# Will this change to a Trainium2 kernel pass its check?

The kernel runs 3 model parts in a row (eva02, sana, gemma270) on the 8 cores of one Trainium2 chip. It is written with Tile and Bass and kept as a source tree under src/, which a build step joins into one file. The check builds it, runs it in the instruction-level simulator with the race detector on, and compares the outputs with a reference. The source before the change passes.

## The change

~~~diff
--- a/src/common/env.py
+++ b/src/common/env.py
@@ -4,13 +4,12 @@
 from src.common.rowbias import RowBias
 from src.common.stream import Stream
 from src.common.vectors import Vectors
-NORMS = ("e_a", "e_a2", "e_m", "e_h", "e_p", "s_a", "s_m")
+NORMS = ("e_a", "e_m", "e_h", "e_p", "s_a", "s_m")
 class Env:
     def __init__(self, tc, arena, ins):
         self.tc, self.arena, self.ins, self.nc = tc, arena, ins, tc.nc
         self.lanes, self.stream, self.consts = Lanes(tc), Stream(tc, arena), Consts(tc, arena)
         e, s, g = (lambda n: ins["eva02_" + n]), (lambda n: ins["sana_" + n]), (lambda n: ins["gemma270_" + n])
-        self.vec_n = Vectors(tc, arena, "vec_n", 3392, [("e_" + n, e(n)) for n in ("g_a", "b_a", "b_q", "b_k", "b_v")])
         self.vec_a = Vectors(tc, arena, "vec_a", 1856, [("e_" + n, e(n)) for n in ("g_m", "b_m", "g_hid", "b_hid")]
                              + [("g_" + n, g(n)) for n in ("g_a", "g_a2", "g_m", "g_m2", "g_qn", "g_kn")] + [("g_" + n, g(n)[0, :]) for n in ("cos", "sin")])
         self.vec_b = Vectors(tc, arena, "vec_b", 2624, [("s_" + n, s(n)) for n in ("g_a", "b_a", "g_m", "b_m", "b_q", "b_mup")], overlap=True)
--- a/src/common/exchange.py
+++ b/src/common/exchange.py
@@ -8,6 +8,13 @@
         self.tc, self.cc, self.sem = tc, cc, dict(zip(NAMES, cc.sems))
     def gather(self, name, out, in_, pattern="R p f -> S p R f", block=False):
         self._broadcast(name, out, in_, block, repeat=pattern)
+    def gathers(self, *transfers, pattern="R p f -> S p R f"):
+        for name, out, in_ in transfers:
+            inc = self.cc.remote_dma_broadcast_einops(out, in_, remote_sem=self.sem[name], local_sem=self.sem["sent"], repeat=pattern)
+            self.cc.wait_inc(self.sem[name], inc, acquire=[out])
+    def left(self, *sources):
+        total = len(sources) * self.tc.nc.gpsimd.remote_dma_broadcast_local_sem_inc
+        self.cc.wait_inc(self.sem["sent"], total, acquire_for_writing=list(sources), block_collective=True)
     def swap(self, name, out, in_, pattern="R P S F -> S P R F", block=False):
         self._broadcast(name, out, in_, block, rearrange=pattern)
     def _broadcast(self, name, out, in_, block, **how):
@@ -42,7 +49,7 @@
                     self.cc.wait_inc(self.sem[name], total, acquire=[out])
                 yield core
 def buffers(t):
-    return [t[n][:] for n in ("b0", "b1", "b2", "b3", "own", "h2T_par", "stat_par", "part_in", "hT_s_par", "every", "h2T_s_par", "part_s_in", "x_in", "x2_all", "parts")]
+    return [t[n][:] for n in ("g0", "g1", "g2", "g3", "own", "h2T_par", "stat_par", "part_in", "hT_s_par", "every", "h2T_s_par", "part_s_in", "x_in", "x2_all", "parts")]
 def opened(tc, t, rows):
     return tc.collective(replica_groups=GROUPS, shared_outs=buffers(t) + [r[:, :] for r in rows], sems=len(NAMES))
 
--- a/src/eva02/attention.py
+++ b/src/eva02/attention.py
@@ -1,50 +1,55 @@
+from src.common.warm import spin
 from src.eva02.mixing import Mixing
 from src.eva02.own_norm import biases, gains
 from src.eva02.pairs import Pairs
 from src.eva02.project import K, Q, V, Projections
 from src.eva02.scores import Maxima
-from src.eva02.tables import tables
+from src.eva02.tables import expand, tables
 BEHIND = {1: [(4, 1)], 2: [(5, 0)], 3: [(5, 1), (6, 0)], 4: [(6, 1)], 5: [(7, 0)], 6: [(7, 1)]}
 SCORES = {1: (0, 1), 9: (9, 10), 10: (), 11: (11, 12), 12: (), 13: (13, 14), 14: (), 16: ()}
 PRODUCTS = {9: (8, 9), 10: (), 11: (10, 11), 12: (), 13: (12, 13), 14: (), 15: (14, 15), 16: ()}
 def projections(env, s, t, pr, mx):
-    pr.by_tokens((K, 0))
+    spin(env.nc, s, env.arena, 7, env.consts.ones, t["m_row"][:, 0:512], 6, [])
     a, b = tables(env, s, t)
+    pr.read[6], pr.read[7] = b[0:1], b[1:2]
+    for q in range(2):
+        for i in (K, Q):
+            pr.part((i, 0), q)
     pr.scale((K, 0), a)
-    pr.finish((Q, 0))
-    pr.read[1], pr.read[3] = b[0:1], b[1:2]
+    pr.scale((Q, 0))
+    pr.part((K, 1), 0)
     pr.turn((K, 0))
-    pr.scale((Q, 0))
-    pr.matmuls((K, 1), range(4))
+    pr.part((Q, 1), 0)
     pr.turn((Q, 0))
-    pr.finish((K, 1), range(4, 8))
-    env.stream.lift("start", s, s.pe, pr.last)
-    mx.pairs.read = {0: pr.read[1], 2: a}
+    mx.pairs.read = {2: a, 0: pr.read[0] + pr.read[1]}
     for u in ((K, 0), (Q, 0)):
         s.pe.wait(*pr.turned[u])
     mx.unit(0, 0, 2)
-    pr.scale((K, 1), b)
-    pr.matmuls((V, 0), range(4))
+    pr.part((K, 1), 1)
     mx.unit(1, 0, 0)
-    pr.finish((V, 0), range(4, 8))
+    pr.part((Q, 1), 1)
+    env.stream.lift("start", s, s.pe, pr.last)
+    pr.scale((K, 1), b, s.pool)
+    pr.scale((Q, 1), (), s.pool)
+    mx.unit(2, 0, 2)
+    pr.part((V, 0), 0)
+    pr.part((V, 0), 1)
     pr.turn((K, 1))
-    mx.unit(2, 0, 2)
-    pr.matmuls((Q, 1), range(4))
     mx.unit(3, 0, 0)
-    pr.finish((Q, 1), range(4, 8))
+    pr.part((V, 1), 0)
     s.pe.wait(*pr.turned[K, 1])
     mx.unit(0, 1, 2)
-    pr.scale((Q, 1))
-    pr.matmuls((V, 1), range(4))
+    pr.part((V, 1), 1)
     mx.unit(1, 1, 0)
     pr.turn((Q, 1))
     mx.unit(2, 1, 2)
     pr.values(0, 6)
     mx.unit(3, 1, 0)
-    pr.finish((V, 1), range(4, 8))
+    mx.pairs.read[1] = pr.read[2]
     mx.pairs.read[3] = pr.read[6] + pr.read[7]
 def run(env, s, t):
     pairs = Pairs(s)
+    expand(env, s, t)
     pr = Projections(env, s, t, gains(env, s, t, biases(env, s, t)))
     mx, mix = Maxima(env, s, t, pairs), Mixing(env, s, t, pairs)
     projections(env, s, t, pr, mx)
@@ -84,6 +89,6 @@
     s.hold(s.act, s.act.n, t["recip"])
     s.reads(env.consts.half, env.consts.first)
     lanes += [(s.pe, end), (s.act, s.act.n - 1)]
-    names = ("expand", "a0", "a1", "a2", "a3", "b0", "b1", "b2", "b3", "w_gain", "bias", "bias16", "raw", "trig", "turn", "qk", "val", "probs", "m_row", "max_part", "max_neg")
+    names = ("angles", "expand", "g0", "g1", "g2", "g3", "w_gain", "gain", "gain16", "bias", "bias16", "b_qkv", "raw", "trig", "turn", "qk", "val", "probs", "m_row", "max_part", "max_neg")
     s.hold_all(lanes, *(t[n] for n in names))
 
--- a/src/eva02/layer.py
+++ b/src/eva02/layer.py
@@ -3,9 +3,11 @@
     section, g = env.lanes.section, lambda n: env.ins["eva02_" + n]
     with section("e_norm") as s:
         own_norm.run(env, s, t, g)
-    ex.to_partner(*((f"h{i}", t[f"b{i}"][:], t[f"a{i}"][:]) for i in range(4)))
+    pieces = [t[f"xT{i}"][:].rearrange("p k c -> p (k c)") for i in range(4)]
+    ex.gathers(*((f"h{i}", t[f"g{i}"][:], pieces[i]) for i in range(4)))
     with section("e_attention") as s:
         attention.run(env, s, t)
+    ex.left(*pieces)
     ex.swap("mix", t["own"][:], t["mix"][:])
     env.stream.settle()
     with section("e_out") as s:
--- a/src/eva02/loads.py
+++ b/src/eva02/loads.py
@@ -1,7 +1,7 @@
 from src.common.stream import Load, by_rows
 from src.eva02.config import CHUNK, chunk
 def loads(g):
-    qkv = [part for i, n in enumerate(("w_q", "w_k", "w_v")) for part in by_rows(g(n), 0, 8, lambda v, i=i: v[:, i], step=8)]
+    qkv = [(lambda v, i=i: v[:, i], g(n)[:, :].rearrange("(p k) c -> p k c", k=8)) for i, n in enumerate(("w_q", "w_k", "w_v"))]
     out = [Load((3, 8, 128), qkv)]
     for a, b in ((0, 3), (3, 6), (6, 8)):
         out.append(Load((b - a, 1024), by_rows(g("w_o"), a, b)))
--- a/src/eva02/mixing.py
+++ b/src/eva02/mixing.py
@@ -1,4 +1,3 @@
-import concourse.bass as bass
 from src.common.ops import FN, MULT
 from src.eva02.config import SCALE, half
 ROWS = [slice(0, 64), slice(64, 128)]
@@ -6,7 +5,6 @@
 class Mixing:
     def __init__(self, env, s, t, pairs):
         self.s, self.t, self.nc, self.ar, self.c, self.pairs = s, t, env.nc, env.arena, env.consts, pairs
-        self.odd = env.nc.vector.partition_id() % 2
         self.at, self.exps, self.p_read, self.rec_read = {}, {}, {}, []
     def dots(self, n, pair=None):
         ch, r = divmod(n, 8)
@@ -52,9 +50,8 @@
             s.dve.wait(s.pe, ready)
             a = s.dve.sig(nc.vector.reciprocal(out=rec[:], in_=o[:, 512:1024]))
             s.dve.wait(s.dve, a)
-        odd = self.odd if ch == 0 else 1 - self.odd
-        out = t["mix"][:].rearrange("p (s two) c -> p two s c", two=2)[:, bass.ds(odd, 1)]
-        n = s.dve.sig(nc.vector.tensor_tensor(out=out, in0=o[:, 0:512].rearrange("p (o s c) -> p o s c", o=1, s=4), in1=rec[:].rearrange("p (o s c) -> p o s c", o=1, s=4), op=MULT))
+        by = lambda ap: ap.rearrange("p (s c) -> p s c", s=8)
+        n = s.dve.sig(nc.vector.tensor_tensor(out=t["mix"][:, :, ch * 64:ch * 64 + 64], in0=by(o[:, 0:512]), in1=by(rec[:]), op=MULT))
         self.rec_read = [(s.dve, n)]
         s.hold(s.dve, n, o, t["mix"], rec)
 
--- a/src/eva02/mlp_in.py
+++ b/src/eva02/mlp_in.py
@@ -7,7 +7,6 @@
 def open_residual(env, s, t):
     nc, ar, c = env.nc, env.arena, env.consts
     env.rows.wait(s)
-    s.pe.wait_dma(env.sem("x_own"), 16)
     env.vec_a.transpose(s, c.ident, 0, 3)
     env.vec_b.transpose(s, c.ident, 0, 2, lane=s.act)
     for cols, bank in OUT_PARTS:
--- a/src/eva02/own_norm.py
+++ b/src/eva02/own_norm.py
@@ -1,94 +1,82 @@
-import concourse.bass as bass
 from src.common.linear import accumulate
 from src.common.norm import RowNorm
 from src.common.ops import ADD, MULT
 from src.common.warm import spin
 from src.eva02.config import EPS, half
-from src.eva02.tables import expand
+SMALL = 5
 def loads(env, s, t, g):
     nc, c = env.nc, env.consts
-    x = lambda q, i: q.dma_start(out=t["x4"][:, i], in_=g("x")[i * 128:i * 128 + 128, :]).then_inc(env.sem(f"x{i}"), 16)
-    for i in range(4):
-        x((nc.sync, nc.scalar)[i % 2], i)
+    for i, queue in enumerate((nc.sync, nc.scalar)):
+        queue.dma_start(out=t["x_own"][:, half(i)], in_=g("x")[:, half(i)]).then_inc(env.sem(f"x{i}"), 16)
+    env.stream.pump(s, 1)
     c.load(nc.scalar)
+    small = lambda dst, src: nc.scalar.dma_start(out=dst, in_=src).then_inc(env.sem("small"), 16)
+    small(t["bias16"][:], g("b_a")[:].rearrange("(p k) -> p k", k=8))
+    small(t["gain16"][:], g("g_a")[:].rearrange("(p k) -> p k", k=8))
+    for i, n in enumerate("qkv"):
+        small(t["b_qkv"][:, i:i + 1], g(f"b_{n}")[:].unsqueeze(1))
     nc.scalar.preload_act_table_set("abs_reciprocal_sqrt_and_small")
-    env.vec_n.load(s, nc.scalar, False)
-    env.stream.pump(s, 1)
-    pid = nc.sync.partition_id()
     for i, n in enumerate(("cos", "sin")):
-        for part in range(2):
-            first = pid % 2 * 512 if part == 0 else 512 - pid % 2 * 512
-            src = g(n)[bass.ds(first, 512), :].rearrange("(t p) c -> p t c", p=128)
-            nc.sync.dma_start(out=t["angles"][:, i, part * 4:part * 4 + 4], in_=src).then_inc(env.sem(f"angles{i}"), 16)
-    nc.sync.dma_start(out=t["x_own"][:], in_=g("x")[bass.ds(pid // 2 * 128, 128), :]).then_inc(env.sem("x_own"), 16)
+        for u in range(2):
+            src = g(n)[u * 512:u * 512 + 512, :].rearrange("(m t) c -> t m c", t=64)
+            nc.sync.dma_start(out=t["angles"][u * 64:u * 64 + 64, i], in_=src).then_inc(env.sem(f"angles{i}"), 16)
     env.vec_a.load(s, nc.sync, True)
     env.rows.load(nc.sync)
     env.vec_b.load(s, nc.sync, False)
 def run(env, s, t, g):
-    nc, ar, c = env.nc, env.arena, env.consts
+    nc, ar, c, xh = env.nc, env.arena, env.consts, t["xh"]
+    zero = s.pool.sig(nc.gpsimd.memset(t["m_row"][:], 0.0))
+    s.hold(s.pool, s.pool.sig(nc.gpsimd.memset(t["parts"][:], 0.0)), t["parts"])
     loads(env, s, t, g)
     c.start(s)
-    norms, xh_read = {}, {}
-    def statistics(i):
-        norms[i] = RowNorm(env, s, ("e_a", "e_a2")[i % 2], EPS)
+    s.pe.wait(s.dve, s.dve.n)
+    spin(nc, s, ar, 6, c.ones, t["m_row"][:, 0:512], 8, [(s.pool, zero)])
+    norm = RowNorm(env, s, "e_a", EPS)
+    for i in range(2):
         s.dve.wait_dma(env.sem(f"x{i}"), 16)
-        for h in range(2):
-            norms[i].chunk(t["x4"][:, i, half(h)])
-        norms[i].finish()
-    def turn(i):
-        xh = t["xh"][:, i % 2]
-        if i > 1:
-            s.dve.wait(s.pe, xh_read[i - 2])
-        s.pe.wait(*norms[i].apply(xh, t["x4"][:, i]))
-        for k in range(8):
-            v = nc.tensor.transpose(ar.bank16(i)[:, k * 128:k * 128 + 128], xh[:, k * 128:k * 128 + 128], c.ident)
-        xh_read[i] = s.pe.sig(v)
-        s.act.wait(s.pe, xh_read[i])
-        a = s.act.sig(nc.scalar.copy(t[f"a{i}"][:].rearrange("p k c -> p (k c)"), ar.bank16(i)))
-        s.hold(s.act, a, t[f"a{i}"], *([ar.pairs[i // 2]] if i % 2 else []))
-    s.pool.sig(nc.gpsimd.memset(t["m_row"][:], 0.0))
-    s.hold(s.pool, s.pool.sig(nc.gpsimd.memset(t["parts"][:], 0.0)), t["parts"])
-    expand(env, s, t)
-    statistics(0)
-    statistics(1)
+        norm.chunk(t["x_own"][:, half(i)])
+    norm.finish()
     ready = c.cast(s)
     s.pe.wait(s.dve, ready)
-    warm = lambda n: spin(nc, s, ar, 6, c.ident, c.half[:].rearrange("p a b -> p (a b)"), n, [])
-    turn(0)
-    warm(4)
-    statistics(2)
-    turn(1)
-    env.vec_n.transpose(s, c.ident, ready, 7, lane=s.act)
-    warm(4)
-    statistics(3)
-    turn(2)
-    warm(2)
-    turn(3)
-    s.hold(s.act, env.vec_n.ready, ar.pairs[3])
+    s.pe.wait(*norm.apply(xh[:], t["x_own"][:]))
+    tiles = xh[:].rearrange("t (p k) -> t k p", k=8)
+    for q, lane in enumerate((s.dve, s.act)):
+        ps = ar.bank16(q)[:, 0:512].rearrange("p (k c) -> p k c", k=4)
+        for k in range(4):
+            v = nc.tensor.transpose(ps[:, k], tiles[:, 4 * q + k], c.ident)
+        lane.wait(s.pe, s.pe.sig(v))
+        for h in range(2):
+            dst, src = t[f"xT{2 * h + q}"], ps[:, :, h * 64:h * 64 + 64]
+            n = lane.sig(nc.scalar.copy(dst[:], src) if lane is s.act else nc.vector.tensor_copy(dst[:], src))
+            s.hold(lane, n, dst)
+        s.hold(lane, n, ar.pairs[0])
+    s.hold(s.pe, s.pe.n, ar.pairs[3])
     nc.scalar.preload_act_table_set("natural_log_exp_and_others")
-    s.uses(t["m_row"], t["x4"], t["xh"], t["x_own"], env.rows.tile, t["angles"])
+    s.uses(t["m_row"], t["x_own"], xh, env.rows.tile)
 def biases(env, s, t):
-    nc, ar, v, w = env.nc, env.arena, env.vec_n, env.stream.peek(0)
-    b16 = s.dve.sig(nc.vector.tensor_copy(t["bias16"][:], v.cols[:, 8:16]))
+    nc, ar, w = env.nc, env.arena, env.stream.peek(0)
     load, _ = env.stream.take(s)
-    s.pe.wait(s.dve, b16)
+    s.pe.wait_dma(env.sem("small"), 16 * SMALL)
     for i in range(3):
-        x = accumulate(nc, s, ar.bank(6)[:, i:i + 1], [(w[:, i, k, :], t["bias16"][:, k:k + 1]) for k in range(8)])
+        x = accumulate(nc, s, ar.bank(2)[:, i:i + 1], [(w[:, i, k, :], t["bias16"][:, k:k + 1]) for k in range(8)])
     p = s.pe.sig(x)
     def add():
         s.dve.wait(s.pe, p)
-        s.act.wait(s.dve, s.dve.sig(nc.vector.tensor_tensor(out=t["bias"][:], in0=ar.bank(6)[:, 0:3], in1=v.cols[:, 16:19], op=ADD)))
+        n = s.dve.sig(nc.vector.tensor_tensor(out=t["bias"][:], in0=ar.bank(2)[:, 0:3], in1=t["b_qkv"][:], op=ADD))
+        s.act.wait(s.dve, n)
+        return n
     return load, p, add
 def gains(env, s, t, bias):
-    nc, v, w, (load, p, add) = env.nc, env.vec_n, env.stream.peek(0), bias
+    nc, w, (load, p, add) = env.nc, env.stream.peek(0), bias
+    s.dve.wait_dma(env.sem("small"), 16 * SMALL)
+    s.dve.wait(s.dve, s.dve.sig(nc.vector.tensor_copy(t["gain"][:], t["gain16"][:])))
     s.dve.wait_dma(*env.stream.landed(0))
     counts = []
     for k in range(8):
-        counts.append(s.dve.sig(nc.vector.tensor_scalar(out=t["w_gain"][:, :, k, :], in0=w[:, :, k, :], scalar1=v.cols[:, k:k + 1], scalar2=None, op0=MULT)))
+        counts.append(s.dve.sig(nc.vector.tensor_scalar(out=t["w_gain"][:, :, k, :], in0=w[:, :, k, :], scalar1=t["gain"][:, k:k + 1], scalar2=None, op0=MULT)))
         if k == 4:
-            add()
+            added = add()
     env.stream.give(s, load, p)
     s.hold(s.dve, counts[-1], env.stream.slot(load))
-    s.reads(v.cols)
-    return counts
+    return counts, added
 
--- a/src/eva02/plan.py
+++ b/src/eva02/plan.py
@@ -4,8 +4,7 @@
     "expand": ([128, 2, 8, 64], BF16, "work", 4096),
     "angles": ([128, 2, 8, 32], BF16, "work", 8192),
     "raw": ([128, 3, 1024], BF16, "work", 9216),
-    "x4": ([128, 4, 1024], BF16, "work", 15360),
-    "xh": ([128, 2, 1024], BF16, "work", 9216),
+    "xh": ([128, 1024], BF16, "work", 9216),
     "w_gain": ([128, 3, 8, 128], BF16, "work", 23552),
     "turn": ([128, 2, 2, 512], BF16, "work", 15360),
     "probs": ([128, 6, 2, 512], BF16, "work", 23552),
@@ -14,6 +13,9 @@
     "xh_m": ([128, 1024], BF16, "work", 37888),
     "bias": ([128, 3], F32, "work", 44032),
     "bias16": ([128, 8], BF16, "work", 44064),
+    "gain16": ([128, 8], BF16, "work", 44096),
+    "gain": ([128, 8], F32, "work", 44128),
+    "b_qkv": ([128, 3], BF16, "work", 44160),
     "x2": ([128, 1024], F32, "work", 0),
     "h2T": ([128, 8, 128], BF16, "land", 17664),
     "gate_b": ([128, 448], F32, "work", 4096),
@@ -39,5 +41,6 @@
     "max_neg": ([128, 2, 8], BF16, "cache", 28800),
     "b_gu": ([128, 2, 1344], BF16, "cache", 28928),
 }
-PLAN |= {f"{h}{i}": ([128, 8, 128], BF16, "cache", 8192 * n + 2048 * i) for n, h in enumerate("ab") for i in range(4)}
+PLAN |= {f"xT{i}": ([128, 4, 64], BF16, "work", 44224 + 512 * i) for i in range(4)}
+PLAN |= {f"g{i}": ([128, 8, 256], BF16, "cache", 4096 * i) for i in range(4)}
 
--- a/src/eva02/project.py
+++ b/src/eva02/project.py
@@ -1,33 +1,24 @@
 from src.common.ops import FN, MULT
 from src.eva02.config import half
 Q, K, V = 0, 1, 2
-BANK = {(K, 0): 0, (K, 1): 1, (Q, 0): 2, (V, 0): 3, (Q, 1): 2, (V, 1): 3}
+BANK = {(K, 0): 0, (Q, 0): 1, (K, 1): 2, (Q, 1): 3, (V, 0): 2, (V, 1): 3}
 TURN = {(K, 0): 6, (Q, 0): 7, (K, 1): 6, (Q, 1): 7}
 class Projections:
-    def __init__(self, env, s, t, gained):
-        self.env, self.s, self.t, self.gained = env, s, t, gained
+    def __init__(self, env, s, t, ready):
+        self.env, self.s, self.t, (self.gained, added) = env, s, t, ready
         self.nc, self.ar, self.c = env.nc, env.arena, env.consts
-        self.raw, self.scaled, self.rotated, self.turned, self.read = {}, {}, {}, {}, {}
+        self.raw, self.scaled, self.rotated, self.turned, self.read = {}, {}, {}, {}, {2: [(s.dve, added)]}
         self.w = t["w_gain"]
-    def _matmul(self, u, k, j, start, stop):
-        out = self.ar.bank(BANK[u])[:, j * 128:j * 128 + 128]
-        return self.nc.tensor.matmul(out, self.w[:, u[0], k, :], self.t[f"{'ab'[u[1]]}{j}"][:, k, :], start=start, stop=stop)
-    def matmuls(self, u, ks):
-        if ks[0] == 0:
-            for w in self.read.get(BANK[u], ()):
-                self.s.pe.wait(*w)
-        for k in ks:
-            for j in range(4):
-                v = self._matmul(u, k, j, k == 0 and j == 0, k == 7 and j == 3)
-        return v
-    def finish(self, u, ks=range(8)):
-        self._raw(u, self.matmuls(u, ks))
-    def by_tokens(self, u):
-        for j in range(4):
-            for k in range(8):
-                self.s.pe.wait(self.s.dve, self.gained[k])
-                v = self._matmul(u, k, j, j == 0 and k == 0, j == 3 and k == 7)
-        self._raw(u, v)
+    def part(self, u, q):
+        s, piece = self.s, self.t[f"g{2 * u[1] + q}"][:].rearrange("p r (k c) -> p r k c", k=4)
+        for w in self.read.get(BANK[u], ()) if q == 0 else ():
+            s.pe.wait(*w)
+        out = self.ar.bank(BANK[u]).rearrange("p (r c) -> p r c", r=8)
+        for k in range(4):
+            s.pe.wait(s.dve, self.gained[4 * q + k])
+            v = self.nc.tensor.matmul(out, self.w[:, u[0], 4 * q + k, :], piece[:, :, k], start=q == 0 and k == 0, stop=q == 1 and k == 3)
+        if q == 1:
+            self._raw(u, v)
     def _raw(self, u, last):
         nc, s, (i, ch) = self.nc, self.s, u
         self.last = s.pe.sig(last)
@@ -35,20 +26,21 @@
         out = self.t["raw"][:, i, half(ch)]
         self.raw[u] = s.act.sig(nc.scalar.activation(out=out, in_=self.ar.bank(BANK[u]), func=FN.Identity, bias=self.t["bias"][:, i:i + 1], scale=1.0))
         self.read[BANK[u]] = [(s.act, self.raw[u])]
-    def scale(self, u, ready=()):
-        nc, s, t, (i, ch), b = self.nc, self.s, self.t, u, len(self.scaled) % 2
+    def scale(self, u, ready=(), lane=None):
+        s, t, (i, ch), b = self.s, self.t, u, len(self.scaled) % 2
+        lane = lane or s.dve
         for x in ready:
-            s.dve.wait(*x)
-        s.dve.wait(s.act, self.raw[u])
+            lane.wait(*x)
+        lane.wait(s.act, self.raw[u])
         if b in self.rotated:
-            s.dve.wait(s.pe, self.rotated[b])
+            lane.wait(s.pe, self.rotated[b])
         raw = t["raw"][:, i, half(ch)].unsqueeze(1).to_broadcast([128, 2, 512])
-        self.scaled[u] = b, s.dve.sig(nc.vector.tensor_tensor(out=t["turn"][:, b], in0=raw, in1=t["trig"][:, :, half(ch)], op=MULT))
+        self.scaled[u] = b, lane, lane.sig(lane.eng.tensor_tensor(out=t["turn"][:, b], in0=raw, in1=t["trig"][:, :, half(ch)], op=MULT))
     def turn(self, u):
-        nc, s, (i, ch), bank, (b, ready) = self.nc, self.s, u, TURN[u], self.scaled[u]
+        nc, s, (i, ch), bank, (b, *ready) = self.nc, self.s, u, TURN[u], self.scaled[u]
         for w in self.read.get(bank, ()):
             s.pe.wait(*w)
-        s.pe.wait(s.dve, ready)
+        s.pe.wait(*ready)
         for j, m in enumerate((self.c.ident, self.c.rot)):
             v = nc.tensor.matmul(self.ar.bank(bank), m, self.t["turn"][:, b, j], start=j == 0, stop=j == 1)
         self.rotated[b] = s.pe.sig(v)
--- a/src/eva02/tables.py
+++ b/src/eva02/tables.py
@@ -5,20 +5,18 @@
         s.pool.wait_dma(env.sem(f"angles{i}"), 32)
         out = t["expand"][:, i].rearrange("p t (j two) -> p t j two", two=2)
         env.expanded.append(s.pool.sig(nc.gpsimd.tensor_copy(out, t["angles"][:, i].unsqueeze(3).to_broadcast([128, 8, 32, 2]))))
-    s.hold(s.pool, env.expanded[1], t["expand"])
-BANKS = ((4, 5), (1, 3))
+BANKS = ((4, 5), (6, 7))
 def tables(env, s, t):
-    nc, ar, c, out = env.nc, env.arena, env.consts, []
-    for ch in range(2):
-        got = []
-        for i, lane in enumerate((s.dve, s.act)):
+    nc, ar, c, out = env.nc, env.arena, env.consts, [[], []]
+    for i, lane in enumerate((s.dve, s.act)):
+        s.pe.wait(s.pool, env.expanded[i])
+        for ch in range(2):
             ps = ar.bank16(BANKS[ch][i])[:, 0:512]
             for k in range(4):
                 for h in range(2):
-                    v = nc.tensor.transpose(ps[h * 64:h * 64 + 64, k * 128:k * 128 + 128], t["expand"][:, i, 4 * ch + k, :], c.ident)
+                    v = nc.tensor.transpose(ps[h * 64:h * 64 + 64, k * 128:k * 128 + 128], t["expand"][:, i, 2 * k + ch, :], c.ident)
             lane.wait(s.pe, s.pe.sig(v))
             dst = t["trig"][:, i, half(ch)]
-            got.append((lane, lane.sig(nc.scalar.copy(dst, ps) if lane is s.act else nc.vector.tensor_copy(dst, ps))))
-        out.append(got)
+            out[ch].append((lane, lane.sig(nc.scalar.copy(dst, ps) if lane is s.act else nc.vector.tensor_copy(dst, ps))))
     return out
 
--- a/src/main.py
+++ b/src/main.py
@@ -4,7 +4,7 @@
 from src.common.env import Env
 ALL, PAIR = ("core_a", "core_b", "hbm"), "hbm"
 def input_shard_spec():
-    spec = {"eva02_x": (PAIR, None), "gemma270_w_down": (ALL, None)}
+    spec = {"eva02_x": (("hbm", "core_a", "core_b"), None), "gemma270_w_down": (ALL, None)}
     spec |= {f"eva02_w_{n}": (None, ALL) for n in "qkv"} | {f"eva02_b_{n}": (ALL,) for n in "qkv"}
     spec |= {n: (None, PAIR) for n in ("eva02_w_gate", "eva02_w_up", "sana_w_k", "sana_w_v", "sana_w_mup")}
     spec |= {n: (PAIR, None) for n in ("eva02_w_down", "sana_w_mdown")}
~~~

## Review

The change gathers normed pieces from all cores into g0 to g3, replaces the partner copies and adds small tiles in the work region. First question: what regions, offsets and sizes does src/eva02/plan.py give to the tiles that the change places or moves?

~~~text
$ cat -n src/eva02/plan.py | sed -n '1,60p'
1	from src.common.ops import BF16, F32
2	PLAN = {
3	    "trig": ([128, 2, 1024], BF16, "work", 0),
4	    "expand": ([128, 2, 8, 64], BF16, "work", 4096),
5	    "angles": ([128, 2, 8, 32], BF16, "work", 8192),
6	    "raw": ([128, 3, 1024], BF16, "work", 9216),
7	    "x4": ([128, 4, 1024], BF16, "work", 15360),
8	    "xh": ([128, 2, 1024], BF16, "work", 9216),
9	    "w_gain": ([128, 3, 8, 128], BF16, "work", 23552),
10	    "turn": ([128, 2, 2, 512], BF16, "work", 15360),
11	    "probs": ([128, 6, 2, 512], BF16, "work", 23552),
12	    "recip": ([128, 512], F32, "work", 35840),
13	    "x_own": ([128, 1024], BF16, "work", 39936),
14	    "xh_m": ([128, 1024], BF16, "work", 37888),
15	    "bias": ([128, 3], F32, "work", 44032),
16	    "bias16": ([128, 8], BF16, "work", 44064),
17	    "x2": ([128, 1024], F32, "work", 0),
18	    "h2T": ([128, 8, 128], BF16, "land", 17664),
19	    "gate_b": ([128, 448], F32, "work", 4096),
20	    "silu": ([128, 3, 448], BF16, "work", 6144),
21	    "b_kv": ([128, 2, 576], BF16, "work", 30720),
22	    "b_md": ([128, 1152], BF16, "work", 33024),
23	    "up_b": ([128, 448], F32, "work", 27520),
24	    "hid": ([128, 2, 1344], BF16, "work", 8832),
25	    "hidT": ([128, 2, 11, 128], BF16, "work", 14208),
26	    "y": ([128, 1152], BF16, "work", 19840),
27	    "part_out": ([128, 1024], BF16, "work", 37888),
28	    "stat": ([128, 2, 24], F32, "consts", 5952),
29	    "stat_all": ([128, 2, 2, 24], F32, "consts", 6144),
30	    "own": ([128, 8, 128], BF16, "land", 0),
31	    "h2T_par": ([128, 8, 128], BF16, "land", 2048),
32	    "part_in": ([128, 1024], BF16, "land", 4096),
33	    "stat_par": ([128, 2, 24], F32, "land", 6144),
34	    "val": ([128, 8, 128], BF16, "cache", 18432),
35	    "qk": ([128, 2, 1024], BF16, "cache", 20480),
36	    "m_row": ([128, 1024], BF16, "cache", 24576),
37	    "mix": ([128, 8, 128], BF16, "cache", 26624),
38	    "max_part": ([128, 8, 2, 2], F32, "cache", 28672),
39	    "max_neg": ([128, 2, 8], BF16, "cache", 28800),
40	    "b_gu": ([128, 2, 1344], BF16, "cache", 28928),
41	}
42	PLAN |= {f"{h}{i}": ([128, 8, 128], BF16, "cache", 8192 * n + 2048 * i) for n, h in enumerate("ab") for i in range(4)}
~~~

The plan places xh and raw both from work byte 9216, angles at 8192, and the new xT tiles start at work byte 44224, with g0 at cache byte 0. Which lines in src/ define the regions work, cache, land and consts, and their sizes?

~~~text
$ grep -rnE '"(work|cache|land|consts)"|alloc|REGION|region' src
src/sana/plan.py:3:    "xh_s": ([128, 1152], BF16, "work", 0),
src/sana/plan.py:4:    "state": ([128, 165], BF16, "work", 2304),
src/sana/plan.py:5:    "rden": ([128, 3, 12], F32, "work", 2912),
src/sana/plan.py:6:    "hT_s": ([128, 9, 128], BF16, "work", 4096),
src/sana/plan.py:7:    "kk": ([128, 2, 576], BF16, "work", 6400),
src/sana/plan.py:8:    "vv": ([128, 2, 18, 33], BF16, "work", 8704),
src/sana/plan.py:9:    "mix_s": ([128, 1152], BF16, "work", 11104),
src/sana/plan.py:10:    "mixT": ([128, 9, 128], BF16, "work", 13408),
src/sana/plan.py:11:    "bd": ([128, 9, 132], BF16, "work", 15712),
src/sana/plan.py:12:    "qT": ([128, 9, 128], BF16, "work", 22144),
src/sana/plan.py:13:    "x3": ([128, 1152], F32, "work", 26752),
src/sana/plan.py:14:    "hidT_s": ([128, 2, 12, 128], BF16, "work", 31360),
src/sana/plan.py:15:    "h2T_s": ([128, 9, 128], BF16, "work", 37888),
src/sana/plan.py:16:    "part_s": ([128, 1152], BF16, "work", 11104),
src/sana/plan.py:17:    "y1": ([128, 1152], BF16, "work", 22144),
src/sana/plan.py:18:    "every": ([128, 8, 165], BF16, "land", 6336),
src/sana/plan.py:19:    "hT_s_par": ([128, 9, 128], BF16, "land", 8992),
src/sana/plan.py:20:    "h2T_s_par": ([128, 9, 128], BF16, "land", 11296),
src/sana/plan.py:21:    "part_s_in": ([128, 1152], BF16, "land", 13600),
src/common/rowbias.py:10:    def __init__(self, tc, arena, name, region, at, width, entries):
src/common/rowbias.py:12:        self.tile = arena.place(name, [128, width], BF16, region, at)
src/common/rowbias.py:13:        self.landed = tc.alloc_semaphore(name)
src/common/norm.py:3:    p = lambda n, w, o: arena.place(f"{name}_{n}", [128, w], F32, "consts", at + o)
src/common/arena.py:4:SIZES = {"consts": 6784, "rows": 4480, "cache": 34816, "land": 19744, "work": 46272, "ring": SLOTS * SLOT}
src/common/arena.py:5:REGIONS, TOTAL = {}, 0
src/common/arena.py:7:    REGIONS[_name] = (TOTAL, _size)
src/common/arena.py:14:    def place(self, name, shape, dtype, region, at):
src/common/arena.py:18:        start, length = REGIONS[region]
src/common/arena.py:19:        assert at % 32 == 0 and at + size <= length, (name, region, at, size, length)
src/common/arena.py:20:        return self.nc.alloc_sbuf_tensor_at(name, shape, dtype, offset=self.base + start + at)
src/common/stream.py:8:        self.filled = [tc.alloc_semaphore(f"filled{i}") for i in range(SLOTS)]
src/common/lanes.py:43:        self.sets = [[tc.alloc_semaphore(f"{e}{i}") for e in ("pe", "act", "dve", "pool")] for i in range(2)]
src/common/consts.py:13:        self.full = arena.place("tables_f", [128, 2, 128], F32, "consts", 0)
src/common/consts.py:14:        self.half = arena.place("tables_b", [128, 3, 128], BF16, "consts", 1024)
src/common/consts.py:15:        self.small = arena.place("small", [128, 8], F32, "consts", 1792)
src/common/consts.py:17:        self.first = arena.place("first_rows", [128, 128], BF16, "consts", 6528)
src/common/consts.py:19:        self.landed = tc.alloc_semaphore("tables")
src/common/vectors.py:9:        self.rows = arena.place(name + "_rows", [128, 128], BF16, "consts", at + 512)
src/common/vectors.py:10:        self.cols = arena.place(name + "_cols", [128, 128], F32, "consts", at)
src/common/vectors.py:11:        self.landed, self.total = tc.alloc_semaphore(name), 0
(83 lines in all)
~~~

SIZES in src/common/arena.py gives work 46272 bytes, and xT3 ends at 44224+4*512, which is 46272, so it just fits. Next, src/common/exchange.py, which holds the transfers: which semaphores and counts do to_partner, _broadcast and swap use, and who waits on sent at present?

~~~text
$ cat -n src/common/exchange.py | sed -n '1,47p'
1	from concourse import mybir
2	from concourse.replica_groups import get_cc_xor_peer_info
3	from src.common.ops import GROUPS
4	NAMES = ("h0", "h1", "h2", "h3", "mix", "h_mlp", "stats", "part", "h_s", "states", "h2_s", "part_s", "tokens", "x2", "parts", "y0", "y1", "sent")
5	PAIR_INC = 16
6	class Exchange:
7	    def __init__(self, tc, cc):
8	        self.tc, self.cc, self.sem = tc, cc, dict(zip(NAMES, cc.sems))
9	    def gather(self, name, out, in_, pattern="R p f -> S p R f", block=False):
10	        self._broadcast(name, out, in_, block, repeat=pattern)
11	    def swap(self, name, out, in_, pattern="R P S F -> S P R F", block=False):
12	        self._broadcast(name, out, in_, block, rearrange=pattern)
13	    def _broadcast(self, name, out, in_, block, **how):
14	        inc = self.cc.remote_dma_broadcast_einops(out, in_, remote_sem=self.sem[name], local_sem=self.sem["sent"], **how)
15	        self.cc.wait_inc(self.sem["sent"], self.tc.nc.gpsimd.remote_dma_broadcast_local_sem_inc, acquire_for_writing=[in_], block_collective=True)
16	        self.cc.wait_inc(self.sem[name], inc, acquire=[out], block_collective=block)
17	    def _arms(self):
18	        for arm in self.tc.SwitchCoreId([mybir.EngineType.Pool]):
19	            core = arm.logical % 128
20	            yield core % 8, lambda x, arm=arm, core=core: get_cc_xor_peer_info(core, x, node_id_4=arm.node_id_4)
21	    def _send(self, name, out, in_, peer, **how):
22	        self.cc.remote_dma(out, in_, remote_sem=self.sem[name], pid=peer.peer_pid, routing_id=peer.peer_routing_id, dma_engine_mask=peer.peer_dma_mask, **how)
23	    def to_partner(self, *transfers):
24	        for _, route in self._arms():
25	            peer = route(1)
26	            for name, out, in_ in transfers:
27	                self._send(name, out, in_, peer, local_sem=self.sem["sent"])
28	            total = len(transfers) * bin(peer.peer_dma_mask).count("1")
29	            self.cc.wait_inc(self.sem["sent"], total, acquire_for_writing=[x[2] for x in transfers], block_collective=True)
30	        for name, out, _ in transfers:
31	            self.cc.wait_inc(self.sem[name], PAIR_INC, acquire=[out])
32	    def to_first(self, name, slot, in_):
33	        for rank, route in self._arms():
34	            if rank:
35	                self._send(name, slot(rank), in_, route(rank))
36	    def on_first(self, name, out, announce=True):
37	        for rank, route in self._arms():
38	            if rank == 0:
39	                core = route.__defaults__[1]
40	                total = sum(bin(get_cc_xor_peer_info(core + r, r).peer_dma_mask).count("1") for r in range(1, 8))
41	                if announce:
42	                    self.cc.wait_inc(self.sem[name], total, acquire=[out])
43	                yield core
44	def buffers(t):
45	    return [t[n][:] for n in ("b0", "b1", "b2", "b3", "own", "h2T_par", "stat_par", "part_in", "hT_s_par", "every", "h2T_s_par", "part_s_in", "x_in", "x2_all", "parts")]
46	def opened(tc, t, rows):
47	    return tc.collective(replica_groups=GROUPS, shared_outs=buffers(t) + [r[:, :] for r in rows], sems=len(NAMES))
~~~

_broadcast waits on sent before the arrival count. How do the lanes in src/common/lanes.py count, wait, hold and hand over tiles between sections?

~~~text
$ cat -n src/common/lanes.py | sed -n '1,52p'
1	from contextlib import contextmanager
2	class Lane:
3	    def __init__(self, eng, sem):
4	        self.eng, self.sem, self.n, self.seen = eng, sem, 0, {}
5	    def sig(self, inst):
6	        inst.then_inc(self.sem, 1)
7	        self.n += 1
8	        return self.n
9	    def wait(self, other, n):
10	        if n > self.seen.get(id(other), 0):
11	            self.seen[id(other)] = n
12	            self.eng.wait_ge(other.sem, n)
13	    def wait_dma(self, sem, n):
14	        self.eng.wait_ge(sem, n)
15	class Section:
16	    def __init__(self, nc, sems):
17	        self.pe, self.act, self.dve, self.pool = (
18	            Lane(e, s) for e, s in zip((nc.tensor, nc.scalar, nc.vector, nc.gpsimd), sems)
19	        )
20	        self.done, self.all, self.read, self.late, self.norm_read = {}, [], [], [], {}
21	    def hold(self, lane, n, *tensors):
22	        self.done.setdefault((lane.sem, n), []).extend(t[:] for t in tensors)
23	    def hold_all(self, waits, *tensors):
24	        for w in waits:
25	            self.hold(*w, *tensors)
26	    def uses(self, *tensors):
27	        self.all.extend(tensors)
28	    def reads(self, *tensors):
29	        self.read.extend(tensors)
30	    def close(self):
31	        first = max(self.pe.n - 1, 1)
32	        for tensor, given in self.late:
33	            if not given():
34	                self.hold(self.pe, first, tensor)
35	        self.hold(self.dve, 1, *self.read)
36	        lanes = [x for x in (self.pe, self.act, self.dve, self.pool) if x.n]
37	        for x in lanes:
38	            self.hold(x, x.n, *self.all)
39	        return self.done
40	class Lanes:
41	    def __init__(self, tc):
42	        self.tc = tc
43	        self.sets = [[tc.alloc_semaphore(f"{e}{i}") for e in ("pe", "act", "dve", "pool")] for i in range(2)]
44	        self.turn = 0
45	    @contextmanager
46	    def section(self, name):
47	        s = Section(self.tc.nc, self.sets[self.turn])
48	        self.turn ^= 1
49	        done = {}
50	        with self.tc.tile_critical(name=name, done=done):
51	            yield s
52	            done.update(s.close())
~~~

Sections alternate two semaphore sets. Hazards: angles, gain16 and b_qkv filled in e_norm but undeclared there, sent counts, banks 2 and 3, pool lane release. In which order does src/eva02/attention.py run its section?

~~~text
$ cat -n src/eva02/attention.py | sed -n '1,80p'
1	from src.eva02.mixing import Mixing
2	from src.eva02.own_norm import biases, gains
3	from src.eva02.pairs import Pairs
4	from src.eva02.project import K, Q, V, Projections
5	from src.eva02.scores import Maxima
6	from src.eva02.tables import tables
7	BEHIND = {1: [(4, 1)], 2: [(5, 0)], 3: [(5, 1), (6, 0)], 4: [(6, 1)], 5: [(7, 0)], 6: [(7, 1)]}
8	SCORES = {1: (0, 1), 9: (9, 10), 10: (), 11: (11, 12), 12: (), 13: (13, 14), 14: (), 16: ()}
9	PRODUCTS = {9: (8, 9), 10: (), 11: (10, 11), 12: (), 13: (12, 13), 14: (), 15: (14, 15), 16: ()}
10	def projections(env, s, t, pr, mx):
11	    pr.by_tokens((K, 0))
12	    a, b = tables(env, s, t)
13	    pr.scale((K, 0), a)
14	    pr.finish((Q, 0))
15	    pr.read[1], pr.read[3] = b[0:1], b[1:2]
16	    pr.turn((K, 0))
17	    pr.scale((Q, 0))
18	    pr.matmuls((K, 1), range(4))
19	    pr.turn((Q, 0))
20	    pr.finish((K, 1), range(4, 8))
21	    env.stream.lift("start", s, s.pe, pr.last)
22	    mx.pairs.read = {0: pr.read[1], 2: a}
23	    for u in ((K, 0), (Q, 0)):
24	        s.pe.wait(*pr.turned[u])
25	    mx.unit(0, 0, 2)
26	    pr.scale((K, 1), b)
27	    pr.matmuls((V, 0), range(4))
28	    mx.unit(1, 0, 0)
29	    pr.finish((V, 0), range(4, 8))
30	    pr.turn((K, 1))
31	    mx.unit(2, 0, 2)
32	    pr.matmuls((Q, 1), range(4))
33	    mx.unit(3, 0, 0)
34	    pr.finish((Q, 1), range(4, 8))
35	    s.pe.wait(*pr.turned[K, 1])
36	    mx.unit(0, 1, 2)
37	    pr.scale((Q, 1))
38	    pr.matmuls((V, 1), range(4))
39	    mx.unit(1, 1, 0)
40	    pr.turn((Q, 1))
41	    mx.unit(2, 1, 2)
42	    pr.values(0, 6)
43	    mx.unit(3, 1, 0)
44	    pr.finish((V, 1), range(4, 8))
45	    mx.pairs.read[3] = pr.read[6] + pr.read[7]
46	def run(env, s, t):
47	    pairs = Pairs(s)
48	    pr = Projections(env, s, t, gains(env, s, t, biases(env, s, t)))
49	    mx, mix = Maxima(env, s, t, pairs), Mixing(env, s, t, pairs)
50	    projections(env, s, t, pr, mx)
51	    mx.prepare(0)
52	    mix.dots(0, 2)
53	    ahead = pairs.free(3)
54	    s.pe.wait(*pr.turned[Q, 1])
55	    p = mx.scores(4, 0, ahead)
56	    pr.values(1, 3)
57	    rows = mx.rows(0, 1)
58	    pairs.read[1] = rows + pr.read[3]
59	    mix.dots(1, 0)
60	    mx.reduce(4, 0, ahead, p)
61	    pairs.rotate((1, 0, 3))
62	    for n in range(1, 17):
63	        if n in (1, 8):
64	            if n == 8:
65	                mix.dots(n)
66	            for w in rows:
67	                s.pe.wait(*w)
68	        for m in SCORES.get(n, (n,)):
69	            mix.scores(m)
70	        for i, half in BEHIND.get(n, ()):
71	            pair = pairs.take()
72	            mx.reduce(i, half, pair, mx.scores(i, half, pair))
73	        if n == 7:
74	            mx.prepare(1)
75	            rows, lanes = mx.rows(1, 3), [(s.dve, s.dve.n)]
76	            pairs.rotate((0, 1) if mix.at[7] == 1 else (1, 0))
77	        for m in PRODUCTS.get(n, (n - 1,)):
78	            end = mix.products(m, 2 + m // 8)
79	        if n == 8:
80	            mix.divide(0, 2, end, on_act=False)
~~~

The change trims the uses of e_norm, and angles goes from them. What do turn and values in src/eva02/project.py wait for, and which banks do they write?

~~~text
$ cat -n src/eva02/project.py | sed -n '1,69p'
1	from src.common.ops import FN, MULT
2	from src.eva02.config import half
3	Q, K, V = 0, 1, 2
4	BANK = {(K, 0): 0, (K, 1): 1, (Q, 0): 2, (V, 0): 3, (Q, 1): 2, (V, 1): 3}
5	TURN = {(K, 0): 6, (Q, 0): 7, (K, 1): 6, (Q, 1): 7}
6	class Projections:
7	    def __init__(self, env, s, t, gained):
8	        self.env, self.s, self.t, self.gained = env, s, t, gained
9	        self.nc, self.ar, self.c = env.nc, env.arena, env.consts
10	        self.raw, self.scaled, self.rotated, self.turned, self.read = {}, {}, {}, {}, {}
11	        self.w = t["w_gain"]
12	    def _matmul(self, u, k, j, start, stop):
13	        out = self.ar.bank(BANK[u])[:, j * 128:j * 128 + 128]
14	        return self.nc.tensor.matmul(out, self.w[:, u[0], k, :], self.t[f"{'ab'[u[1]]}{j}"][:, k, :], start=start, stop=stop)
15	    def matmuls(self, u, ks):
16	        if ks[0] == 0:
17	            for w in self.read.get(BANK[u], ()):
18	                self.s.pe.wait(*w)
19	        for k in ks:
20	            for j in range(4):
21	                v = self._matmul(u, k, j, k == 0 and j == 0, k == 7 and j == 3)
22	        return v
23	    def finish(self, u, ks=range(8)):
24	        self._raw(u, self.matmuls(u, ks))
25	    def by_tokens(self, u):
26	        for j in range(4):
27	            for k in range(8):
28	                self.s.pe.wait(self.s.dve, self.gained[k])
29	                v = self._matmul(u, k, j, j == 0 and k == 0, j == 3 and k == 7)
30	        self._raw(u, v)
31	    def _raw(self, u, last):
32	        nc, s, (i, ch) = self.nc, self.s, u
33	        self.last = s.pe.sig(last)
34	        s.act.wait(s.pe, self.last)
35	        out = self.t["raw"][:, i, half(ch)]
36	        self.raw[u] = s.act.sig(nc.scalar.activation(out=out, in_=self.ar.bank(BANK[u]), func=FN.Identity, bias=self.t["bias"][:, i:i + 1], scale=1.0))
37	        self.read[BANK[u]] = [(s.act, self.raw[u])]
38	    def scale(self, u, ready=()):
39	        nc, s, t, (i, ch), b = self.nc, self.s, self.t, u, len(self.scaled) % 2
40	        for x in ready:
41	            s.dve.wait(*x)
42	        s.dve.wait(s.act, self.raw[u])
43	        if b in self.rotated:
44	            s.dve.wait(s.pe, self.rotated[b])
45	        raw = t["raw"][:, i, half(ch)].unsqueeze(1).to_broadcast([128, 2, 512])
46	        self.scaled[u] = b, s.dve.sig(nc.vector.tensor_tensor(out=t["turn"][:, b], in0=raw, in1=t["trig"][:, :, half(ch)], op=MULT))
47	    def turn(self, u):
48	        nc, s, (i, ch), bank, (b, ready) = self.nc, self.s, u, TURN[u], self.scaled[u]
49	        for w in self.read.get(bank, ()):
50	            s.pe.wait(*w)
51	        s.pe.wait(s.dve, ready)
52	        for j, m in enumerate((self.c.ident, self.c.rot)):
53	            v = nc.tensor.matmul(self.ar.bank(bank), m, self.t["turn"][:, b, j], start=j == 0, stop=j == 1)
54	        self.rotated[b] = s.pe.sig(v)
55	        s.act.wait(s.pe, self.rotated[b])
56	        self.turned[u] = (s.act, s.act.sig(nc.scalar.copy(self.t["qk"][:, i, half(ch)], self.ar.bank(bank))))
57	        self.read[bank] = [self.turned[u]]
58	    def values(self, ch, bank):
59	        nc, s, t = self.nc, self.s, self.t
60	        s.pe.wait(s.act, self.raw[V, ch])
61	        for w in self.read.get(bank, ()):
62	            s.pe.wait(*w)
63	        for j in range(4):
64	            col = ch * 512 + j * 128
65	            v = nc.tensor.transpose(self.ar.bank16(bank)[:, j * 128:j * 128 + 128], t["raw"][:, V, col:col + 128], self.c.ident)
66	        p = s.pe.sig(v)
67	        s.act.wait(s.pe, p)
68	        out = t["val"][:, ch * 4:ch * 4 + 4].rearrange("p a b -> p (a b)")
69	        self.read[bank] = [(s.act, s.act.sig(nc.scalar.copy(out, self.ar.bank16(bank)[:, 0:512])))]
~~~

The lanes hand a done dictionary to tile_critical. Where in lib/concourse is tile_critical defined and where are wait_inc and block_collective handled?

~~~text
$ grep -rnE 'def tile_critical|def manual_schedule|def wait_inc|block_collective|acquire_for_writing|def remote_dma_broadcast' lib/concourse
(library or docs, not printed)
~~~

values waits for raw of V, and the grep pointed to tile_rust.pyi line 849 for tile_critical and to tile.py lines 607 to 806 for the collective. Which passages in docs/ explain done in a critical section?

~~~text
$ grep -rnE 'tile_critical|done=|`done`|release.*tile|clear.*semaphore|semaphore.*clear' docs
(library or docs, not printed)
~~~

What rules does the text at lines 600 to 679 of lib/concourse/tile.py give for a slot, for sends and for their waits?

~~~text
$ cat -n lib/concourse/tile.py | sed -n '600,679p'
(library or docs, not printed)
~~~

How does wait_inc at lines 727 to 806 of lib/concourse/tile.py treat arrivals, later writers and block_collective, and is a late sent wait allowed?

~~~text
$ cat -n lib/concourse/tile.py | sed -n '727,806p'
(library or docs, not printed)
~~~

For a local_sem= slot, the docstring of TileCollectiveContext in tile.py asks for an executed wait for everything sent on it, ahead of the next REBASE and also ahead of any signal by which another core may overwrite a source. The grep in docs/ pointed to programming-models/02-tile.md lines 135 to 173. What do these lines say of a tensor left out of done, and of DMAs that a section starts?

~~~text
$ cat -n docs/trainium-docs/programming-models/02-tile.md | sed -n '116,176p'
(library or docs, not printed)
~~~

The banks of pair 1 are another open hazard. Which pairs does src/eva02/scores.py write in unit, rows and scores, and what do these wait for?

~~~text
$ cat -n src/eva02/scores.py | sed -n '1,41p'
1	from src.common.ops import MAX, MIN, X
2	from src.eva02.config import half as columns
3	ROWS = [slice(0, 64), slice(64, 128)]
4	class Maxima:
5	    def __init__(self, env, s, t, pairs):
6	        self.s, self.t, self.nc, self.ar, self.c, self.pairs = s, t, env.nc, env.arena, env.consts, pairs
7	    def scores(self, i, half, pair):
8	        qk, banks = self.t["qk"], self.ar.pairs[pair]
9	        for h in range(2):
10	            r = ROWS[h]
11	            v = self.nc.tensor.matmul(banks[:, columns(h)], qk[r, 0, i * 128:i * 128 + 128], qk[r, 1, columns(half)], start=True, stop=True)
12	        return self.s.pe.sig(v)
13	    def reduce(self, i, half, pair, p):
14	        s = self.s
15	        s.dve.wait(s.pe, p)
16	        n = s.dve.sig(self.nc.vector.tensor_reduce(out=self.t["max_part"][:, i, half], in_=self.ar.pairs[pair][:].rearrange("p (h c) -> p h c", h=2), axis=X, op=MAX, negate=True))
17	        self.pairs.read[pair] = [(s.dve, n)]
18	    def unit(self, i, half, pair):
19	        self.reduce(i, half, pair, self.scores(i, half, self.pairs.free(pair)))
20	    def prepare(self, ch):
21	        nc, s, t = self.nc, self.s, self.t
22	        i4 = slice(ch * 4, ch * 4 + 4)
23	        s.dve.wait(s.dve, s.dve.n)
24	        out = t["max_neg"][:, :, i4].rearrange("p h i -> p i h")
25	        self.ready = s.dve.sig(nc.vector.tensor_tensor(out=out, in0=t["max_part"][:, i4, 0], in1=t["max_part"][:, i4, 1], op=MIN))
26	    def rows(self, ch, pair):
27	        nc, s, t = self.nc, self.s, self.t
28	        self.pairs.free(pair)
29	        s.pe.wait(s.dve, self.ready)
30	        ps = self.ar.bank(2 * pair)
31	        for h in range(2):
32	            for j in range(4):
33	                v = nc.tensor.matmul(ps[h * 64:h * 64 + 1, j * 128:j * 128 + 128], t["max_neg"][:, h, ch * 4 + j:ch * 4 + j + 1], self.c.ident, start=True, stop=True)
34	        p = s.pe.sig(v)
35	        c5 = columns(ch)
36	        s.dve.wait(s.pe, p)
37	        s.act.wait(s.pe, p)
38	        n = s.dve.sig(nc.vector.tensor_copy(t["m_row"][0:1, c5], ps[0:1, :]))
39	        a = s.act.sig(nc.scalar.copy(t["m_row"][64:65, c5], ps[64:65, :]))
40	        self.pairs.read[pair] = [(s.dve, n), (s.act, a)]
41	        return self.pairs.read[pair]
~~~

Still open: angles, bias16, gain16 and b_qkv are left out of done in e_norm, and three narrow DMAs fill b_qkv. Does the changed kernel pass?

## Verdict

1. The change: each core norms 128 rows, broadcasts xT0-xT3 into g0-g3 and projects from these.
2. Memory: xT3 ends at 44224+4*512=46272, the size of work. g0-g3 fill cache 0 to 16384, and hold_all lists the g tiles.
3. Sends: previously to_partner itself executed a wait on sent after its sends. Now left waits for four broadcasts on sent before swap. Arrivals use h0-h3 separately.
4. Banks: K1 waits for added in bank 2; V0 and V1 wait for the raw reads of banks 2 and 3. Tables in 6 and 7 are covered by read[6] and read[7]. rows frees pair 1 and writes bank 2, values waits for raw of V1.
5. Pool scaling waits for raw, trig and rotated; turn waits for that lane. The section's close in lanes.py lists the pool count in done.
6. Layout: column r*64+c is row (r%2)*512+(r//2)*128+ch*64+c in both g and the tables; features p*8+k match weights, gain and bias.
7. Weightiest, open: e_norm fills angles, bias16, gain16 and b_qkv without listing them. 02-tile.md says this keeps drains with a warning; the body waits for small (5*16) and angles (32) come before the reads. Three narrow DMAs into adjacent b_qkv columns were not checked against write-granularity rules. Both likely come out harmless.

Forecast: passes.

## The check

~~~text
tile_stack_eva02_sana_gemma270.py: 48 modules, 2067 lines
Relative error of output 0 in the simulator: 4.933e-03
Relative error of output 1 in the simulator: 4.373e-03
Relative error of output 2 in the simulator: 5.830e-03
1 passed
~~~

## What the pass rests on

The run passed with errors near 5e-3. In part, the loop over read at q == 0 appears to be what keeps V off banks 2 and 3 until ACT has read K and Q of half 1. How does docs/ describe the race detector for PSUM?

~~~text
$ grep -rnE '[Rr]ace detect|RaceCondition|SemaphoreRace|vector clock' docs
(library or docs, not printed)
~~~

Which lines of src/eva02/project.py hold the wait loop in part, and what does turn wait for now?

~~~text
$ cat -n src/eva02/project.py | sed -n '1,61p'
1	from src.common.ops import FN, MULT
2	from src.eva02.config import half
3	Q, K, V = 0, 1, 2
4	BANK = {(K, 0): 0, (Q, 0): 1, (K, 1): 2, (Q, 1): 3, (V, 0): 2, (V, 1): 3}
5	TURN = {(K, 0): 6, (Q, 0): 7, (K, 1): 6, (Q, 1): 7}
6	class Projections:
7	    def __init__(self, env, s, t, ready):
8	        self.env, self.s, self.t, (self.gained, added) = env, s, t, ready
9	        self.nc, self.ar, self.c = env.nc, env.arena, env.consts
10	        self.raw, self.scaled, self.rotated, self.turned, self.read = {}, {}, {}, {}, {2: [(s.dve, added)]}
11	        self.w = t["w_gain"]
12	    def part(self, u, q):
13	        s, piece = self.s, self.t[f"g{2 * u[1] + q}"][:].rearrange("p r (k c) -> p r k c", k=4)
14	        for w in self.read.get(BANK[u], ()) if q == 0 else ():
15	            s.pe.wait(*w)
16	        out = self.ar.bank(BANK[u]).rearrange("p (r c) -> p r c", r=8)
17	        for k in range(4):
18	            s.pe.wait(s.dve, self.gained[4 * q + k])
19	            v = self.nc.tensor.matmul(out, self.w[:, u[0], 4 * q + k, :], piece[:, :, k], start=q == 0 and k == 0, stop=q == 1 and k == 3)
20	        if q == 1:
21	            self._raw(u, v)
22	    def _raw(self, u, last):
23	        nc, s, (i, ch) = self.nc, self.s, u
24	        self.last = s.pe.sig(last)
25	        s.act.wait(s.pe, self.last)
26	        out = self.t["raw"][:, i, half(ch)]
27	        self.raw[u] = s.act.sig(nc.scalar.activation(out=out, in_=self.ar.bank(BANK[u]), func=FN.Identity, bias=self.t["bias"][:, i:i + 1], scale=1.0))
28	        self.read[BANK[u]] = [(s.act, self.raw[u])]
29	    def scale(self, u, ready=(), lane=None):
30	        s, t, (i, ch), b = self.s, self.t, u, len(self.scaled) % 2
31	        lane = lane or s.dve
32	        for x in ready:
33	            lane.wait(*x)
34	        lane.wait(s.act, self.raw[u])
35	        if b in self.rotated:
36	            lane.wait(s.pe, self.rotated[b])
37	        raw = t["raw"][:, i, half(ch)].unsqueeze(1).to_broadcast([128, 2, 512])
38	        self.scaled[u] = b, lane, lane.sig(lane.eng.tensor_tensor(out=t["turn"][:, b], in0=raw, in1=t["trig"][:, :, half(ch)], op=MULT))
39	    def turn(self, u):
40	        nc, s, (i, ch), bank, (b, *ready) = self.nc, self.s, u, TURN[u], self.scaled[u]
41	        for w in self.read.get(bank, ()):
42	            s.pe.wait(*w)
43	        s.pe.wait(*ready)
44	        for j, m in enumerate((self.c.ident, self.c.rot)):
45	            v = nc.tensor.matmul(self.ar.bank(bank), m, self.t["turn"][:, b, j], start=j == 0, stop=j == 1)
46	        self.rotated[b] = s.pe.sig(v)
47	        s.act.wait(s.pe, self.rotated[b])
48	        self.turned[u] = (s.act, s.act.sig(nc.scalar.copy(self.t["qk"][:, i, half(ch)], self.ar.bank(bank))))
49	        self.read[bank] = [self.turned[u]]
50	    def values(self, ch, bank):
51	        nc, s, t = self.nc, self.s, self.t
52	        s.pe.wait(s.act, self.raw[V, ch])
53	        for w in self.read.get(bank, ()):
54	            s.pe.wait(*w)
55	        for j in range(4):
56	            col = ch * 512 + j * 128
57	            v = nc.tensor.transpose(self.ar.bank16(bank)[:, j * 128:j * 128 + 128], t["raw"][:, V, col:col + 128], self.c.ident)
58	        p = s.pe.sig(v)
59	        s.act.wait(s.pe, p)
60	        out = t["val"][:, ch * 4:ch * 4 + 4].rearrange("p a b -> p (a b)")
61	        self.read[bank] = [(s.act, s.act.sig(nc.scalar.copy(out, self.ar.bank16(bank)[:, 0:512])))]
~~~

The docs grep pointed to 02-psum.md line 206: unordered accesses of two engines to one bank and quadrant raise PsumBankConflict. Without lines 14 and 15 of project.py, does the check report PE and ACT on bank 2 or 3?

The loop at lines 14 and 15 of src/eva02/project.py makes PE wait for the readers that read records for a bank before a new projection starts in it. BANK gives (V, 0) the bank 2 of (K, 1), and (V, 1) the bank 3 of (Q, 1). ACT reads those banks in _raw, and between the two uses PE waits in unit and turn for other results, not for that read of the same bank. Without the loop PE may overwrite bank 2 while ACT still reads K of half 1, so the race detector should object.

~~~diff
--- a/src/eva02/project.py
+++ b/src/eva02/project.py
@@ -11,8 +11,6 @@
         self.w = t["w_gain"]
     def part(self, u, q):
         s, piece = self.s, self.t[f"g{2 * u[1] + q}"][:].rearrange("p r (k c) -> p r k c", k=4)
-        for w in self.read.get(BANK[u], ()) if q == 0 else ():
-            s.pe.wait(*w)
         out = self.ar.bank(BANK[u]).rearrange("p (r c) -> p r c", r=8)
         for k in range(4):
             s.pe.wait(s.dve, self.gained[4 * q + k])
~~~

Data race: the build should succeed, and in the run the race detector should report a PSUM bank conflict or race between a PE matmul of V at line 19 and the ACT activation at line 27, likely first on bank 2.

~~~text
tile_stack_eva02_sana_gemma270.py: 48 modules, 2065 lines
E   concourse.bass_interp.WorkerRaceCondition: Worker process crashed during simulation: 1 (exit code 1), 2 (exit code 1), 3 (exit code 1), 4 (exit code 1), 5 (exit code 1), 6 (exit code 1), 7 (exit code 1), 8 (exit code 1)
E   Worker 1 raised bass_rust.PsumBankConflict: PSUM bank conflict (core 0): PE WRITE(pair1) and the earlier Activation READ(pair1) both use PSUM bank 2, partitions 0-31, and nothing orders them: the earlier instruction is Activation instruction #17 and engine PE is only synchronized with Activation instructions through #16. Two engines may not access one 2048-byte PSUM bank within the same 32-partition quadrant at the same time, reads included and whether or not their bytes overlap (here partitions 0-127 on Activation and 0-127 on PE): the bank is one single-ported RAM per partition and the hardware does not arbitrate. On trn2 the NEFF runs to completion and NRT reports TRAINIUM_NC_ERROR_TYPE_PSUM_COLLISION (NRT_EXEC_COMPLETED_WITH_ERR, code 1004), a colliding read can return corrupted data and a colliding Activation or DVE write is mostly dropped; measured for every pairing of a PE write, an Activation read or write and a DVE read or write in one block, clean across quadrants and across banks. Order the two with a semaphore wait, or put them on different banks. (neuron-cc's schedul
E   Prior Instruction I-517 : ACT Activation wait:S[pe1]>=12 out=[dt.bfloat16@timed_kernel/raw_138_set+1536:[[3072, 128], [1, 512]]] in=[dt.float32@pair1_set:[[1024, 128], [1, 512]], dt.float32@timed_kernel/bias_146_set+1:[[3, 128], [1, 1]], 1, 0] func=ActivationFunctionType.Identity  update:S[act1]++1 layer=timed_kernel
E   Current Instruction I-580 :  PE Matmult out=[dt.float32@pair1_set:[[1024, 128], [1, 512]]] in=[dt.bfloat16@timed_kernel/g0_179_set:[[2048, 128], [256, 8], [1, 64]], dt.bfloat16@timed_kernel/w_gain_140_set+2048:[[3072, 128], [1, 128]]] start_tensor_calc=True stop_tensor_calc=False tile_size=(128, 128) tile_position=(0, 0)  layer=timed_kernel
E   Prior READ AP: PhysicalAccessPattern(ap=[[1024, 128], [1, 512]], offset=0, dtype=dt.float32, dynamic_ap_info=None, memref='pair1', memsetref='pair1_set', shape_register=None, bass_ap=None)
E   Current WRITE AP: PhysicalAccessPattern(ap=[[1024, 128], [1, 512]], offset=0, dtype=dt.float32, dynamic_ap_info=None, memref='pair1', memsetref='pair1_set', shape_register=None, bass_ap=None)
E   Prior Instruction Traceback:
E     File "test_sim_stack_eva02_sana_gemma270.py", line 1161, in test_tile_stack_eva02_sana_gemma270
E       _rtest()
E     File "test_sim_stack_eva02_sana_gemma270.py", line 867, in test_tile_stack_eva02_sana_gemma270
E       _ret = tile_stack_eva02_sana_gemma270_kernel(tc, ins, outs)
E     File "src/main.py:17, in tile_stack_eva02_sana_gemma270_kernel
E       schedule__run(common_env__Env(tc, common_arena__Arena(tc.nc, ctx), ins), outs)
E     File "src/schedule.py:47, in schedule__run
E       sana_layer__enter_section(env, t, ex, eva02_layer__run(env, t, ex))
E     File "src/eva02/layer.py:9, in eva02_layer__run
E       eva02_attention__run(env, s, t)
E     File "src/eva02/attention.py:55, in eva02_attention__run
E       eva02_attention__projections(env, s, t, pr, mx)
E     File "src/eva02/attention.py:28, in eva02_attention__projections
E       pr.part((eva02_project__K, 1), 1)
E     File "src/eva02/project.py:19, in part
E       self._raw(u, v)
E     File "src/eva02/project.py:25, in _raw
E       self.raw[u] = s.act.sig(nc.scalar.activation(out=out, in_=self.ar.bank(eva02_project__BANK[u]), func=common_ops__FN.Identity, bias=self.t["bias"][:, i:i + 1], scale=1.0))
E   Current Instruction Traceback:
E     File "test_sim_stack_eva02_sana_gemma270.py", line 1161, in test_tile_stack_eva02_sana_gemma270
E       _rtest()
E     File "test_sim_stack_eva02_sana_gemma270.py", line 867, in test_tile_stack_eva02_sana_gemma270
E       _ret = tile_stack_eva02_sana_gemma270_kernel(tc, ins, outs)
E     File "src/main.py:17, in tile_stack_eva02_sana_gemma270_kernel
E       schedule__run(common_env__Env(tc, common_arena__Arena(tc.nc, ctx), ins), outs)
E     File "src/schedule.py:47, in schedule__run
E       sana_layer__enter_section(env, t, ex, eva02_layer__run(env, t, ex))
E     File "src/eva02/layer.py:9, in eva02_layer__run
E       eva02_attention__run(env, s, t)
E     File "src/eva02/attention.py:55, in eva02_attention__run
E       eva02_attention__projections(env, s, t, pr, mx)
E     File "src/eva02/attention.py:35, in eva02_attention__projections
E       pr.part((eva02_project__V, 0), 0)
E     File "src/eva02/project.py:17, in part
E       v = self.nc.tensor.matmul(out, self.w[:, u[0], 4 * q + k, :], piece[:, :, k], start=q == 0 and k == 0, stop=q == 1 and k == 3)
E   (The other workers' errors are in this exception's `raised`, and on stderr.)
1 failed
~~~

## Why

In src/eva02/project.py the changed BANK gives (V, 0) bank 2 after (K, 1), and (V, 1) bank 3 after (Q, 1). For these V units, part at q == 0 makes PE wait for the entry in read, set by _raw to ACT's signal for its activation out of that bank. With that loop removed, the run failed with PsumBankConflict: PE's write for (V, 0) was unordered against ACT's read for (K, 1) in bank 2. That bears out the wait for bank 2; bank 3 was not shown separately. The runs do not isolate the gathers, the sent wait in left, tiles missing from e_norm's done, or pool scaling.

In both passing versions, a projection reusing an earlier projection's bank waited for ACT's recorded read; in the changed version without that wait, PE and ACT conflicted on bank 2.

Read before the verdict: src/eva02/plan.py:1-60, src/common/exchange.py:1-47, src/common/lanes.py:1-52, src/eva02/attention.py:1-80, src/eva02/project.py:1-69, lib/concourse/tile.py:600-679, lib/concourse/tile.py:727-806, docs/trainium-docs/programming-models/02-tile.md:116-176, src/eva02/scores.py:1-41.
